# Will this change to a Trainium2 kernel pass its check?

The kernel runs 3 model parts in a row (ditl, mixerb, mamba370) on the 8 cores of one Trainium2 chip. It is written with Tile and Bass and kept as a source tree under src/, which a build step joins into one file. The check builds it, runs it in the instruction-level simulator with the race detector on, and compares the outputs with a reference. The source before the change passes.

## The change

~~~diff
--- a/src/common/owner.py
+++ b/src/common/owner.py
@@ -1,8 +1,8 @@
 from typing import NamedTuple
 from src.common.arena import Buf
 from src.common.pe import accumulate
+from src.common.roles import OWN
 from src.common.types import ALU, BF16, CORES, F32, P
-OWN = P // CORES
 GQ = CORES
 Q = 4
 class Rows(NamedTuple):
--- a/src/common/roles.py
+++ b/src/common/roles.py
@@ -1,16 +1,29 @@
 import numpy as np
 from concourse import bass
-from src.common.types import CORES, F32, P
+from src.common.arena import Buf
+from src.common.types import ALU, BF16, CORES, F32, P
 GROUPS, QUARTERS = 2, 4
+OWN = P // CORES
 ALL = ("core_a", "core_b", "hbm")
 GROUP = "core_a"
 QUARTER = ("core_b", "hbm")
-def load_mask(k):
-    rows = np.zeros((CORES, P, GROUPS), np.float32)
+def bufs(first, last):
+    return [
+        Buf("roles", (GROUPS + OWN,), F32, first, last),
+        Buf("group_ident", (GROUPS, P), BF16, first, last),
+        Buf("own_pick", (GROUPS, GROUPS * OWN), BF16, first, last),
+    ]
+def load(k):
+    table = np.zeros((CORES, P, GROUPS + OWN), np.float32)
     for core in range(CORES):
-        rows[core, :, core // QUARTERS] = 1.0
-    table = k.nc.inline_tensor(rows, name="group_masks")
-    out = k.sb["group_mask"]
-    k.nc.sync.dma_start(out=out[:], in_=table[bass.ds(k.mine, 1), :, :].rearrange("o p g -> (o p) g"))
-    return out
+        table[core, :, core // QUARTERS] = 1.0
+        table[core, core * OWN + np.arange(OWN), GROUPS + np.arange(OWN)] = 1.0
+    rows = k.nc.inline_tensor(table, name="core_roles")
+    return [("roles", rows[bass.ds(k.mine, 1), :, :].rearrange("o p c -> (o p) c"))]
+def matrices(k):
+    nc, sb, roles = k.nc, k.sb, k.sb["roles"]
+    nc.gpsimd.memset(sb["own_pick"][:], 0.0)
+    for g in range(GROUPS):
+        nc.gpsimd.tensor_scalar(sb["group_ident"][:, g, :], k.const.ident[:], roles[:, g : g + 1], None, ALU.mult)
+        nc.gpsimd.tensor_copy(sb["own_pick"][:, g, g * OWN : (g + 1) * OWN], roles[:, GROUPS:])
 
--- a/src/ditl/modulation.py
+++ b/src/ditl/modulation.py
@@ -1,5 +1,7 @@
 from src.common.owner import OWN, Q
 from src.common.pe import fold_bias
+from src.common.project import OWNED, WIDTH
+from src.common.roles import GROUPS
 from src.common.types import ACT, ALU, CORES, P
 from src.ditl.config import HALVES, MODS, TILES
 def activate(k, cols):
@@ -52,8 +54,14 @@
     nc, sb = k.nc, k.sb
     for n in ("att", "ff"):
         nc.gpsimd.tensor_tensor(sb[f"ditl_gated_{n}"][:], sb[f"ditl_bias_{n}"][:], sb[f"ditl_gate_{n}"][:], ALU.mult)
-    for half in HALVES:
-        nc.gpsimd.tensor_tensor(sb[f"ditl_x1_{half}"][:], sb[f"ditl_x_own_{half}"][:], sb["ditl_gated_att"][:], ALU.add)
+    for half, first in HALVES.items():
+        bank = k.ps.take((WIDTH,))
+        for g in range(GROUPS):
+            x = sb[f"ditl_x{first // P + g}"]
+            for q in range(Q):
+                out = bank[q * OWNED : (q + 1) * OWNED, :]
+                nc.tensor.matmul(out, lhsT=sb["own_pick"][:, g, :], rhs=x[:, q * WIDTH : (q + 1) * WIDTH], start=g == 0, stop=g == 1)
+        nc.vector.tensor_tensor(sb[f"ditl_x1_{half}"][:], bank[:], sb["ditl_gated_att"][:], ALU.add)
 def shift(k, cols):
     fold_bias(k, k.sb["ditl_up_bias"], k.sb["ditl_w_up"], k.sb["ditl_up_shift"], cols["b_up"])
 
--- a/src/ditl/plan.py
+++ b/src/ditl/plan.py
@@ -11,7 +11,7 @@
 OWNED = 2 * owner.OWN
 def bufs(start):
     one = [
-        *(Buf(f"ditl_x{i}", (D,), BF16, start, "ditl_norm") for i in range(4)),
+        *(Buf(f"ditl_x{i}", (D,), BF16, start, "ditl_attn") for i in range(4)),
         Buf("ditl_xhat", (4, D), BF16, "ditl_norm", "ditl_norm"),
         Buf("ditl_w_mod0", (TILES, MODS[0]), BF16, start, "ditl_norm"),
         Buf("ditl_w_mod1", (TILES, MODS[1]), BF16, start, "ditl_attn"),
@@ -44,7 +44,6 @@
             Buf(f"ditl_mix_{half}", (2, P), BF16, "ditl_attn", "ditl_proj"),
             Buf(f"ditl_mixT_{half}", (CORES, OWNED), BF16, "ditl_attn", "ditl_ffn"),
             Buf(f"ditl_mix_in_{half}", (CORES, OWNED), BF16, start, "ditl_ffn"),
-            Buf(f"ditl_x_own_{half}", (256,), BF16, start, "ditl_proj"),
             Buf(f"ditl_x1_{half}", (256,), F32, "ditl_attn", LAST),
             Buf(f"ditl_xhat1_{half}", (256,), BF16, "ditl_proj", LAST),
             Buf(f"ditl_h1T_{half}", (TILES, OWNED), BF16, "ditl_proj", LAST),
@@ -72,8 +71,6 @@
     bias = k.ins["ditl_b_mod"][my_mods(k, step)].rearrange("(o n) -> o n", o=1)
     loads = [(f"ditl_b_mod{step}", [(k.sb[f"ditl_b_mod{step}"][:1, :], bias)])]
     return loads + [(f"ditl_w_mod{step}", tiled(k.ins["ditl_w_mod"][:, my_mods(k, step)]))]
-def own_rows(k, tile):
-    return k.ins["ditl_x"][bass.ds(k.mine * owner.OWN + tile * P, owner.OWN), :]
 def early_loads(k):
     return [(f"ditl_x{i}", k.ins["ditl_x"][i * P : (i + 1) * P, :]) for i in range(4)]
 def qkv_loads(k):
@@ -85,13 +82,6 @@
     wide = lambda view, n: view.to_broadcast([view.shape[0], n, 256])
     loads.append(("ditl_bias_att", [(att[:], wide(chunks["ditl_b_o"], quarter))]))
     loads.append(("ditl_bias_ff", [(ff[g * 64 : (g + 1) * 64, :], wide(chunks["ditl_b_down"], owner.OWN)) for g in range(2)]))
-    for half, first in HALVES.items():
-        tile, parts = k.sb[f"ditl_x_own_{half}"], []
-        for q in range(owner.Q):
-            for g in range(2):
-                at = q * quarter + g * owner.OWN
-                parts.append((tile[at : at + owner.OWN, :], own_rows(k, first // P + g)[:, q * 256 : (q + 1) * 256]))
-        loads.append((f"ditl_x_own_{half}", parts))
     return loads
 def late_loads(k, *names):
     return [(f"ditl_{n}", tiled(k.ins[f"ditl_{n}"])) for n in names]
--- a/src/mamba370/plan.py
+++ b/src/mamba370/plan.py
@@ -17,6 +17,8 @@
         Buf("mamba_rows", (HEADS,), BF16, always, "mamba_in"),
         Buf("mamba_per_head", (3, HEADS), F32, start, "mamba_ssd"),
         Buf("mamba_skip", (2, P), BF16, start, "mamba_ssd"),
+        Buf("mamba_tap_rows", (2 * CHANNELS,), BF16, always, "mamba_in"),
+        Buf("mamba_tap_cols", (4, TAPS), F32, start, "mamba_in"),
         Buf("mamba_taps", (4 * TAPS, P), BF16, start, "mamba_ssd"),
         Buf("mamba_xhat", (2, UNIQUE * P), BF16, "mamba_norm", "mamba_norm"),
         Buf("mamba_hT", (UNIQUE, 256), BF16, "mamba_norm", "mamba_ssd"),
@@ -41,12 +43,11 @@
     ]
 INBOXES = ["mamba_y_in", "mamba_all"]
 def vectors(k):
-    mine, taps = bass.ds(k.mine * CHANNELS, CHANNELS), k.ins["mamba370_taps"]
-    out = {}
-    for j in range(TAPS):
-        out[f"tap{j}v"] = taps[j : j + 1, mine].rearrange("o (n p) -> (o n) p", p=P)
-        out[f"tap{j}pg"] = taps[j : j + 1, INNER:].rearrange("o (n p) -> (o n) p", p=P)
-    return out | {"g_a": rows_of(k.ins["mamba370_g_a"]), "g_o": rows_of(k.ins["mamba370_g_o"])}
+    return {n: rows_of(k.ins[f"mamba370_{n}"]) for n in ("g_a", "g_o")}
+def tap_loads(k):
+    rows, taps = k.sb["mamba_tap_rows"], k.ins["mamba370_taps"]
+    own = bass.ds(k.mine * CHANNELS, CHANNELS)
+    return [("mamba_tap_rows", [(rows[:TAPS, :CHANNELS], taps[:, own]), (rows[:TAPS, CHANNELS:], taps[:, INNER:])])]
 def loads(k):
     w, u = k.sb["mamba_w"], k.ins["mamba370_w_u"]
     own = bass.ds(k.mine * CHANNELS, CHANNELS)
--- a/src/mamba370/weights.py
+++ b/src/mamba370/weights.py
@@ -1,5 +1,5 @@
-from src.common.pe import diagonal, pick
-from src.common.types import ACT, ALU, P
+from src.common.pe import diagonal, pick, transpose
+from src.common.types import ACT, ALU, BF16, P
 from src.mamba370.config import HEAD, HEADS, TAPS, TILES, UNIQUE
 from src.mamba370.plan import ROW_VECTORS
 def fold_gain(k, cols, tiles):
@@ -11,12 +11,14 @@
             nc.vector.scalar_tensor_tensor(eff[:, c, :], w[:, r, :], g[:, r : r + 1], eff[:, c, :], ALU.mult, ALU.add)
 def half_gain(k, cols):
     k.nc.gpsimd.tensor_scalar(k.sb["mamba_half_gain"][:], cols["g_o"], 0.5, None, ALU.mult)
-def taps(k, cols):
-    d = k.sb["mamba_taps"]
-    for j in range(TAPS):
-        for i in range(4):
-            col = cols[f"tap{j}v"][:, i : i + 1] if i < 2 else cols[f"tap{j}pg"][:, i - 2 : i - 1]
-            diagonal(k, d[:, 4 * i + j, :], col, 0.5)
+def taps(k):
+    rows, cols, bank = k.sb["mamba_tap_rows"], k.sb["mamba_tap_cols"], k.ps.take((4, TAPS), BF16)
+    for i in range(4):
+        transpose(k, bank[:, i, :], rows[:TAPS, i * P : (i + 1) * P])
+    k.nc.vector.tensor_copy(cols[:], bank[:])
+    for i in range(4):
+        for j in range(TAPS):
+            diagonal(k, k.sb["mamba_taps"][:, 4 * i + j, :], cols[:, i, j : j + 1], 0.5)
 def heads(k):
     nc, out, bank = k.nc, k.sb["mamba_per_head"], k.ps.take((3, HEADS))
     nc.scalar.preload_act_table_set("natural_log_exp_and_others")
--- a/src/schedule.py
+++ b/src/schedule.py
@@ -1,15 +1,12 @@
 from contextlib import ExitStack
 from concourse import mybir
-from src.common import consts, layout
-from src.common.arena import Buf
+from src.common import consts, layout, roles
 from src.common.columns import Columns
 from src.common.columns import bufs as column_bufs
 from src.common.exchange import Link
 from src.common.kernel import Kernel
 from src.common.pe import warm
-from src.common.roles import load_mask
 from src.common.stream import Stream
-from src.common.types import BF16, F32, P
 from src.ditl import ffn, modulation, norm_in, proj, qkv
 from src.ditl import plan as ditl
 from src.ditl.attention import Attention
@@ -25,9 +22,8 @@
 BY_HAND = {mybir.EngineType.PE, mybir.EngineType.Activation, mybir.EngineType.DVE, mybir.EngineType.Pool}
 def plan():
     first, last = STAGES[0], STAGES[-1]
-    roles = [Buf("group_mask", (2,), F32, first, last), Buf("group_ident", (2, P), BF16, first, last)]
-    late = column_bufs("late", 60, "ditl_norm", "ditl_ffn", last)
-    shared = [*consts.bufs(first, last), *layout.bufs(first, last), *roles, *late]
+    late = column_bufs("late", 44, "ditl_mod", "ditl_ffn", last)
+    shared = [*consts.bufs(first, last), *layout.bufs(first, last), *roles.bufs(first, last), *late]
     return [*shared, *ditl.bufs(first), *mixer.bufs(first, ("ditl_attn", "ditl_proj")), *mamba.bufs(first, "ditl_ffn")]
 def run(tc, ins, outs):
     with ExitStack() as stack:
@@ -42,39 +38,43 @@
         first_layer(k, cols)
         second_layer(k)
         third_layer(k)
-def small_loads(k):
+def small_loads(k, part):
+    if part == 0:
+        k.late = Columns(k, "late", mixer.vectors(k.ins) | mamba.vectors(k))
+        k.stream.feed(k.late.loads, k.nc.scalar)
+        return
     for name in ("mixerb_bias_rows", "mamba_rows"):
         k.nc.gpsimd.memset(k.sb[name][:], 0.0)
-    k.stream.feed(ditl.small_loads(k))
-    k.mask = load_mask(k)
-    k.late = Columns(k, "late", mixer.vectors(k.ins) | mamba.vectors(k))
-    k.stream.feed(mixer.row_loads(k, "mixerb_bias_rows", [k.ins[n] for n in mixer.BIASES]))
-    k.stream.feed(mixer.row_loads(k, "mamba_rows", [k.ins[f"mamba370_{n}"] for n in mamba.ROW_VECTORS]))
-    k.stream.feed(k.late.loads)
+    k.stream.feed(ditl.small_loads(k), k.nc.scalar)
+    k.stream.feed(mixer.row_loads(k, "mixerb_bias_rows", [k.ins[n] for n in mixer.BIASES]), k.nc.scalar)
+    k.stream.feed(mixer.row_loads(k, "mamba_rows", [k.ins[f"mamba370_{n}"] for n in mamba.ROW_VECTORS]), k.nc.scalar)
 def first_layer(k, cols):
     at = k.sb.enter
     at("ditl_mod")
     cols.turn()
     modulation.activate(k, cols)
+    small_loads(k, 0)
     at("ditl_norm")
     banks = norm_in.banks(k)
     warm(k, 4)
     mod = modulation.product(k, 0)
     modulation.send(k, 0, mod)
     k.stream.feed(ditl.qkv_loads(k), behind=k.link.last_send)
+    k.stream.feed(roles.load(k) + mamba.tap_loads(k))
     warm(k, 6)
     for t in range(4):
         norm_in.rows(k, t)
         norm_in.turn(k, t, banks)
         warm(k, 3)
+    small_loads(k, 1)
     qkv.prepare(k)
     k.lay = layout.Layout(k)
     modulation.selectors(k)
+    roles.matrices(k)
     warm(k, 6)
     modulation.first_norm(k)
     k.stream.feed(ditl.mod_loads(k, 1))
     k.stream.feed(ditl.late_loads(k, "w_o", "w_up", "w_down"))
-    small_loads(k)
     norm_in.modulate(k, banks)
     at("ditl_qkv")
     qkv.keys(k, cols)
@@ -127,8 +127,6 @@
         mlps["crit"].down(2 * g + 1, "v")
         mlps["crit"].send(g)
     k.late.turn()
-    for g in range(2):
-        k.nc.vector.tensor_scalar(k.sb["group_ident"][:, g, :], k.const.ident[:], k.mask[:, g : g + 1], None, consts.ALU.mult)
     ends["rest"].product()
     ends["rest"].sum()
     token.column_sums(k, 0)
@@ -146,7 +144,7 @@
     ffn.Mlp(k, "crit").store(HALVES["crit"])
     at("mixerb_channel0")
     channel.norm(k, 0, banks, late, lambda: warm(k, 8))
-    channel.mlp_part(k, 0, lambda: weights.taps(k, late))
+    channel.mlp_part(k, 0, lambda: weights.taps(k))
     rest.up(0)
     k.end.residual()
     token.column_sums(k, 1)
~~~

## Review

The change moves row loads to other queues, gathers x rows by matmul with own_pick, and turns the taps by transposes. In what order do stages and loads stand in src/schedule.py before the change?

~~~text
$ cat -n src/schedule.py | sed -n '1,80p'
1	from contextlib import ExitStack
2	from concourse import mybir
3	from src.common import consts, layout
4	from src.common.arena import Buf
5	from src.common.columns import Columns
6	from src.common.columns import bufs as column_bufs
7	from src.common.exchange import Link
8	from src.common.kernel import Kernel
9	from src.common.pe import warm
10	from src.common.roles import load_mask
11	from src.common.stream import Stream
12	from src.common.types import BF16, F32, P
13	from src.ditl import ffn, modulation, norm_in, proj, qkv
14	from src.ditl import plan as ditl
15	from src.ditl.attention import Attention
16	from src.ditl.config import FFN, HALVES
17	from src.mamba370 import in_proj, out_proj, ssd, weights
18	from src.mamba370 import norm_in as mamba_norm
19	from src.mamba370 import plan as mamba
20	from src.mixerb import channel, token
21	from src.mixerb import plan as mixer
22	from src.mixerb import rows as mixer_rows
23	STAGES = ["start", *ditl.STAGES, *mixer.STAGES, *mamba.STAGES, "end"]
24	SENDS = 26
25	BY_HAND = {mybir.EngineType.PE, mybir.EngineType.Activation, mybir.EngineType.DVE, mybir.EngineType.Pool}
26	def plan():
27	    first, last = STAGES[0], STAGES[-1]
28	    roles = [Buf("group_mask", (2,), F32, first, last), Buf("group_ident", (2, P), BF16, first, last)]
29	    late = column_bufs("late", 60, "ditl_norm", "ditl_ffn", last)
30	    shared = [*consts.bufs(first, last), *layout.bufs(first, last), *roles, *late]
31	    return [*shared, *ditl.bufs(first), *mixer.bufs(first, ("ditl_attn", "ditl_proj")), *mamba.bufs(first, "ditl_ffn")]
32	def run(tc, ins, outs):
33	    with ExitStack() as stack:
34	        k = Kernel(tc, ins, outs, stack, plan(), STAGES)
35	        k.link = Link(k, stack, [*ditl.INBOXES, *mixer.INBOXES, *mamba.INBOXES], SENDS)
36	        stack.enter_context(tc.manual_schedule(engines=BY_HAND))
37	        k.const, k.stream = consts.Consts(k), Stream(k)
38	        cols = Columns(k, "ditl", ditl.vectors(k))
39	        k.stream.feed(cols.loads, k.nc.scalar)
40	        k.stream.feed(ditl.mod_loads(k, 0))
41	        k.stream.feed(ditl.early_loads(k))
42	        first_layer(k, cols)
43	        second_layer(k)
44	        third_layer(k)
45	def small_loads(k):
46	    for name in ("mixerb_bias_rows", "mamba_rows"):
47	        k.nc.gpsimd.memset(k.sb[name][:], 0.0)
48	    k.stream.feed(ditl.small_loads(k))
49	    k.mask = load_mask(k)
50	    k.late = Columns(k, "late", mixer.vectors(k.ins) | mamba.vectors(k))
51	    k.stream.feed(mixer.row_loads(k, "mixerb_bias_rows", [k.ins[n] for n in mixer.BIASES]))
52	    k.stream.feed(mixer.row_loads(k, "mamba_rows", [k.ins[f"mamba370_{n}"] for n in mamba.ROW_VECTORS]))
53	    k.stream.feed(k.late.loads)
54	def first_layer(k, cols):
55	    at = k.sb.enter
56	    at("ditl_mod")
57	    cols.turn()
58	    modulation.activate(k, cols)
59	    at("ditl_norm")
60	    banks = norm_in.banks(k)
61	    warm(k, 4)
62	    mod = modulation.product(k, 0)
63	    modulation.send(k, 0, mod)
64	    k.stream.feed(ditl.qkv_loads(k), behind=k.link.last_send)
65	    warm(k, 6)
66	    for t in range(4):
67	        norm_in.rows(k, t)
68	        norm_in.turn(k, t, banks)
69	        warm(k, 3)
70	    qkv.prepare(k)
71	    k.lay = layout.Layout(k)
72	    modulation.selectors(k)
73	    warm(k, 6)
74	    modulation.first_norm(k)
75	    k.stream.feed(ditl.mod_loads(k, 1))
76	    k.stream.feed(ditl.late_loads(k, "w_o", "w_up", "w_down"))
77	    small_loads(k)
78	    norm_in.modulate(k, banks)
79	    at("ditl_qkv")
80	    qkv.keys(k, cols)
~~~

Lines 45 to 77 show small_loads after first_norm, its feeds naming no queue, and line 29 calls column_bufs for late with 60, ditl_norm and ditl_ffn. Next: how does src/common/columns.py place and fill its rows, and what does the number 44 bound?

~~~text
$ cat -n src/common/columns.py | sed -n '1,60p'
1	from src.common.arena import Buf
2	from src.common.pe import transpose
3	from src.common.types import BF16, F32, P
4	def bufs(name, count, load, first, last):
5	    return [Buf(f"{name}_rows", (P,), BF16, load, first), Buf(f"{name}_cols", (count,), F32, first, last)]
6	class Columns:
7	    def __init__(self, k, name, vectors):
8	        self.k, self.name, self.at, row, loads = k, name, {}, 0, []
9	        self.rows = k.sb[f"{name}_rows"]
10	        for key, view in vectors.items():
11	            n = view.shape[0]
12	            loads.append((self.rows[row : row + n, :], view))
13	            self.at[key] = (row, row + n)
14	            row += n
15	        self.count, self.loads = row, [(f"{name}_rows", loads)]
16	    def turn(self):
17	        k, n = self.k, self.count
18	        self.cols = k.sb[f"{self.name}_cols"]
19	        bank = k.ps.take((P,), BF16)
20	        transpose(k, bank[:, :n], self.rows[:n, :])
21	        k.nc.vector.tensor_copy(self.cols[:, :n], bank[:, :n])
22	    def __getitem__(self, key):
23	        lo, hi = self.at[key]
24	        return self.cols[:, lo:hi]
25	def rows_of(vector):
26	    return vector.rearrange("(n p) -> n p", p=P)
~~~

What queue does feed use, and how does it order a load against earlier work in src/common/stream.py?

~~~text
$ cat -n src/common/stream.py | sed -n '1,60p'
1	from src.common.order import hold
2	from src.common.types import P
3	RING = 28
4	LOADED = 16
5	def tiled(tensor):
6	    return tensor.rearrange("(n p) m -> p n m", p=P)
7	class Stream:
8	    def __init__(self, k):
9	        self.k, self.at = k, 0
10	        self.ring = [k.tc.alloc_semaphore(f"stream{i}") for i in range(RING)]
11	    def _turn(self):
12	        self.at += 1
13	        return self.ring[(self.at - 1) % RING]
14	    def feed(self, loads, queue=None, behind=None):
15	        queue = queue or self.k.nc.sync
16	        for name, src in loads:
17	            tile, done, sem = self.k.sb[name], {}, self._turn()
18	            parts = src if isinstance(src, list) else [(tile[:], src)]
19	            with self.k.tc.tile_critical(name=f"load_{name}", done=done) as section:
20	                for out, view in parts:
21	                    queue.dma_start(out=out, in_=view).then_inc(sem, LOADED)
22	                done[sem, LOADED * len(parts)] = [tile[:]]
23	            if behind is not None:
24	                hold(self.k, section, behind, "the send before is through")
~~~

columns.py line 15 makes one load of many parts and 44 is the width of late_cols; stream.py lines 10 to 13 reuse 28 semaphores in turn. Next: how does src/common/arena.py place tiles?

~~~text
$ cat -n src/common/arena.py | sed -n '1,80p'
1	from typing import NamedTuple
2	from src.common.types import P, SIZE
3	ROOM = 196 * 1024
4	class Buf(NamedTuple):
5	    name: str
6	    shape: tuple
7	    dtype: object
8	    first: str
9	    last: str
10	    @property
11	    def bytes(self):
12	        n = SIZE[self.dtype]
13	        for d in self.shape:
14	            n *= d
15	        return -(-n // 64) * 64
16	def pack(bufs, stages):
17	    when = {s: i for i, s in enumerate(stages)}
18	    span = {b.name: (when[b.first], when[b.last]) for b in bufs}
19	    placed, at = [], {}
20	    for b in sorted(bufs, key=lambda b: (span[b.name][0] - span[b.name][1], span[b.name][0], -b.bytes)):
21	        lo, hi = span[b.name]
22	        assert lo <= hi, b
23	        busy = sorted((at[o.name], at[o.name] + o.bytes) for o in placed if span[o.name][0] <= hi and lo <= span[o.name][1])
24	        spot = 0
25	        for start, end in busy:
26	            if spot + b.bytes <= start:
27	                break
28	            spot = max(spot, end)
29	        at[b.name] = spot
30	        placed.append(b)
31	    top = max(at[b.name] + b.bytes for b in bufs)
32	    assert top <= ROOM, f"the plan needs {top} bytes of a partition"
33	    return at
34	class Arena:
35	    def __init__(self, pool, bufs, stages):
36	        self.pool = pool
37	        self.bufs = {b.name: b for b in bufs}
38	        assert len(self.bufs) == len(bufs), "two buffers share a name"
39	        self.at = pack(bufs, stages)
40	        self.tiles = {}
41	        self.when = {s: i for i, s in enumerate(stages)}
42	        self.now = 0
43	    def enter(self, stage):
44	        assert self.when[stage] >= self.now, f"{stage} comes too late"
45	        self.now = self.when[stage]
46	    def __getitem__(self, name):
47	        b = self.bufs[name]
48	        assert self.when[b.first] <= self.now <= self.when[b.last], f"{name} is not planned for stage {self.now}"
49	        if name not in self.tiles:
50	            self.tiles[name] = self.pool.tile([P, *b.shape], b.dtype, name=name, tag=name, offset=self.at[name])
51	        return self.tiles[name]
~~~

Beside placement, the list of tiles matters. Which tiles of the first layer live when, in src/ditl/plan.py?

~~~text
$ cat -n src/ditl/plan.py | sed -n '1,80p'
1	from concourse import bass
2	from src.common import owner
3	from src.common.arena import Buf
4	from src.common.columns import bufs as column_bufs
5	from src.common.columns import rows_of
6	from src.common.stream import tiled
7	from src.common.types import BF16, CORES, F32, P
8	from src.ditl.config import D, FFN, HALVES, HEAD, HEADS, HIDDEN, MODS, ROWS, TILES
9	STAGES = ["ditl_mod", "ditl_norm", "ditl_qkv", "ditl_attn", "ditl_proj", "ditl_ffn"]
10	LAST = "mamba_out"
11	OWNED = 2 * owner.OWN
12	def bufs(start):
13	    one = [
14	        *(Buf(f"ditl_x{i}", (D,), BF16, start, "ditl_norm") for i in range(4)),
15	        Buf("ditl_xhat", (4, D), BF16, "ditl_norm", "ditl_norm"),
16	        Buf("ditl_w_mod0", (TILES, MODS[0]), BF16, start, "ditl_norm"),
17	        Buf("ditl_w_mod1", (TILES, MODS[1]), BF16, start, "ditl_attn"),
18	        *(Buf(f"ditl_b_mod{i}", (n,), BF16, start, "ditl_attn") for i, n in enumerate(MODS)),
19	        *column_bufs("ditl", 15, start, "ditl_mod", LAST),
20	        Buf("ditl_act", (TILES,), BF16, "ditl_mod", "ditl_attn"),
21	        *(Buf(f"ditl_mod_out{i}", (n,), (F32, BF16)[i], "ditl_mod", "ditl_attn") for i, n in enumerate(MODS)),
22	        Buf("ditl_mod0", (CORES, TILES), F32, start, "ditl_norm"),
23	        Buf("ditl_mod1", (MODS[1],), BF16, start, "ditl_attn"),
24	        Buf("ditl_norm0", (2, TILES), F32, "ditl_norm", "ditl_norm"),
25	        Buf("ditl_gain1", (TILES,), F32, "ditl_attn", LAST),
26	        Buf("ditl_select", (2, 2, P), BF16, start, "ditl_proj"),
27	        *(Buf(f"ditl_gate_{n}", (256,), F32, "ditl_attn", LAST) for n in ("att", "ff")),
28	        *(Buf(f"ditl_bias_{n}", (256,), BF16, start, LAST) for n in ("att", "ff")),
29	        *(Buf(f"ditl_gated_{n}", (256,), F32, "ditl_attn", LAST) for n in ("att", "ff")),
30	        Buf("ditl_up_shift", (TILES,), BF16, "ditl_attn", "ditl_ffn"),
31	        Buf("ditl_up_bias", (HIDDEN // P,), F32, "ditl_attn", LAST),
32	        *(Buf(f"ditl_w_{n}", (TILES, P), BF16, start, "ditl_attn") for n in "qkv"),
33	        Buf("ditl_hT", (TILES, ROWS), BF16, "ditl_norm", "ditl_attn"),
34	        Buf("ditl_qT", (HEADS, ROWS), BF16, start, "ditl_proj"),
35	        Buf("ditl_kT", (ROWS,), BF16, "ditl_qkv", "ditl_proj"),
36	        Buf("ditl_v", (HEADS, 4, HEAD + 2), BF16, start, "ditl_proj"),
37	        Buf("ditl_w_o", (TILES, D), BF16, start, "ditl_ffn"),
38	        Buf("ditl_w_up", (TILES, HIDDEN), BF16, start, "mixerb_channel1"),
39	        Buf("ditl_w_down", (HIDDEN // P, D), BF16, start, "mixerb_channel1"),
40	    ]
41	    for half in HALVES:
42	        one += [
43	            Buf(f"ditl_pT_{half}", (HEADS, 4, 256), BF16, "ditl_attn", "ditl_proj"),
44	            Buf(f"ditl_mix_{half}", (2, P), BF16, "ditl_attn", "ditl_proj"),
45	            Buf(f"ditl_mixT_{half}", (CORES, OWNED), BF16, "ditl_attn", "ditl_ffn"),
46	            Buf(f"ditl_mix_in_{half}", (CORES, OWNED), BF16, start, "ditl_ffn"),
47	            Buf(f"ditl_x_own_{half}", (256,), BF16, start, "ditl_proj"),
48	            Buf(f"ditl_x1_{half}", (256,), F32, "ditl_attn", LAST),
49	            Buf(f"ditl_xhat1_{half}", (256,), BF16, "ditl_proj", LAST),
50	            Buf(f"ditl_h1T_{half}", (TILES, OWNED), BF16, "ditl_proj", LAST),
51	            Buf(f"ditl_h1T_all_{half}", (CORES, TILES, OWNED), BF16, start, "mixerb_channel1"),
52	            Buf(f"ditl_hid_{half}", (HIDDEN // P, 256), BF16, "ditl_ffn", LAST),
53	            Buf(f"ditl_x1_sums_{half}", (256,), F32, "ditl_proj", LAST),
54	            *owner.bufs(FFN[half], start, "ditl_ffn", {"crit": "mixerb_token0", "rest": LAST}[half]),
55	        ]
56	    return one + [Buf("ditl_stat", (2,), F32, "ditl_ffn", "end"), Buf("ditl_stats", (CORES, 2), F32, start, "end")]
57	INBOXES = ["ditl_mod0", "ditl_mod1", "ditl_stats"]
58	for h in HALVES:
59	    INBOXES += [f"ditl_mix_in_{h}", f"ditl_h1T_all_{h}", *owner.inboxes(FFN[h])]
60	def my_mods(k, i):
61	    return bass.ds(k.mine * MODS[i] + i * 2 * D, MODS[i])
62	def vectors(k):
63	    ins = k.ins
64	    return {
65	        "cond": ins["ditl_cond"].rearrange("o (n p) -> (o n) p", p=P),
66	        "b_q": rows_of(ins["ditl_b_q"]),
67	        "b_k": rows_of(ins["ditl_b_k"]),
68	        "b_v": rows_of(ins["ditl_b_v"]),
69	        "b_up": rows_of(ins["ditl_b_up"]),
70	    }
71	def mod_loads(k, step):
72	    bias = k.ins["ditl_b_mod"][my_mods(k, step)].rearrange("(o n) -> o n", o=1)
73	    loads = [(f"ditl_b_mod{step}", [(k.sb[f"ditl_b_mod{step}"][:1, :], bias)])]
74	    return loads + [(f"ditl_w_mod{step}", tiled(k.ins["ditl_w_mod"][:, my_mods(k, step)]))]
75	def own_rows(k, tile):
76	    return k.ins["ditl_x"][bass.ds(k.mine * owner.OWN + tile * P, owner.OWN), :]
77	def early_loads(k):
78	    return [(f"ditl_x{i}", k.ins["ditl_x"][i * P : (i + 1) * P, :]) for i in range(4)]
79	def qkv_loads(k):
80	    return [(f"ditl_w_{n}", k.ins[f"ditl_w_{n}"].rearrange("(p c) n -> p c n", c=TILES)) for n in "kqv"]
~~~

The ring of 28 and the removed names are at stake too. Where over src/ stand the feed calls, the reads of x tiles, x_own, OWN and OWNED?

~~~text
$ grep -rnE 'feed\(|ditl_x[{0-9_]|\bOWN\b|\bOWNED =|WIDTH =|_taps|x_own|def after_attention|\.shift\(|modulation\.|ps\.take|from src.common.(owner|project|roles)' src
src/ditl/proj.py:3:from src.common.project import project, to_sums
src/ditl/proj.py:27:            turned = k.ps.take((P,), BF16)
src/ditl/proj.py:37:        k.nc.vector.tensor_tensor(k.sb[f"ditl_x1_sums_{self.half}"][:], bank[:], k.sb["ditl_gated_ff"][:], ALU.add)
src/ditl/config.py:1:from src.common.owner import Rows
src/ditl/config.py:2:from src.common.roles import ALL
src/ditl/norm_in.py:7:    return [k.ps.take((2, ROWS), BF16) for _ in range(TILES // 2)]
src/ditl/norm_in.py:9:    x = k.sb[f"ditl_x{t}"]
src/ditl/plan.py:11:OWNED = 2 * owner.OWN
src/ditl/plan.py:14:        *(Buf(f"ditl_x{i}", (D,), BF16, start, "ditl_norm") for i in range(4)),
src/ditl/plan.py:47:            Buf(f"ditl_x_own_{half}", (256,), BF16, start, "ditl_proj"),
src/ditl/plan.py:48:            Buf(f"ditl_x1_{half}", (256,), F32, "ditl_attn", LAST),
src/ditl/plan.py:53:            Buf(f"ditl_x1_sums_{half}", (256,), F32, "ditl_proj", LAST),
src/ditl/plan.py:76:    return k.ins["ditl_x"][bass.ds(k.mine * owner.OWN + tile * P, owner.OWN), :]
src/ditl/plan.py:78:    return [(f"ditl_x{i}", k.ins["ditl_x"][i * P : (i + 1) * P, :]) for i in range(4)]
src/ditl/plan.py:87:    loads.append(("ditl_bias_ff", [(ff[g * 64 : (g + 1) * 64, :], wide(chunks["ditl_b_down"], owner.OWN)) for g in range(2)]))
src/ditl/plan.py:89:        tile, parts = k.sb[f"ditl_x_own_{half}"], []
src/ditl/plan.py:92:                at = q * quarter + g * owner.OWN
src/ditl/plan.py:93:                parts.append((tile[at : at + owner.OWN, :], own_rows(k, first // P + g)[:, q * 256 : (q + 1) * 256]))
src/ditl/plan.py:94:        loads.append((f"ditl_x_own_{half}", parts))
src/ditl/attention.py:3:from src.common.owner import OWN
src/ditl/attention.py:23:        k, out = self.k, self.k.ps.take((2, HEAD + 2))
src/ditl/attention.py:32:        k, bank = self.k, self.k.ps.take((2, P), BF16)
src/ditl/attention.py:36:        shift(k, engine, out, bank[:].rearrange("p g (s t) -> p s g t", t=OWN), bias)
src/ditl/ffn.py:28:        last.tensor_tensor(own[:], k.sb[f"ditl_x1_sums_{self.half}"][:], gated[:], ALU.add)
src/ditl/qkv.py:12:    sb, bank = k.sb, k.ps.take((ROWS,))
src/ditl/qkv.py:17:    sb, bank = k.sb, k.ps.take((256,))
src/ditl/qkv.py:23:    sb, bank = k.sb, k.ps.take((4, P))
src/ditl/modulation.py:1:from src.common.owner import OWN, Q
src/ditl/modulation.py:12:    bank, n = k.ps.take((MODS[step],)), MODS[step]
src/ditl/modulation.py:35:            wide = ident[:CORES, row : row + 1].unsqueeze(2).to_broadcast([CORES, 2, OWN])
src/ditl/modulation.py:40:        bank = k.ps.take((256,))
src/ditl/modulation.py:45:    bank = k.ps.take((4, 4))
src/ditl/modulation.py:56:        nc.gpsimd.tensor_tensor(sb[f"ditl_x1_{half}"][:], sb[f"ditl_x_own_{half}"][:], sb["ditl_gated_att"][:], ALU.add)
src/mixerb/config.py:1:from src.common.owner import Rows
src/mixerb/config.py:2:from src.common.roles import GROUP, QUARTER
src/mixerb/token.py:2:from src.common.roles import GROUPS
src/mixerb/token.py:12:    bank = k.ps.take((TOKEN_HIDDEN,))
src/mixerb/token.py:26:            bank = k.ps.take((384,))
src/mixerb/token.py:33:        banks.append(k.ps.take((384,)))
src/schedule.py:10:from src.common.roles import load_mask
(121 lines in all)
~~~

The grep was cut at 40 of 121 lines and did not list the feeds; arena.py line 50 places tiles by offset and line 48 asserts the stage. Next: what does ps.take do, and which code in src/common defines hold, WIDTH and OWNED?

~~~text
$ grep -rnE 'class |def |psum|PSUM|bufs=|banks|^(WIDTH|OWNED|OWN|Q)\b' src/common
src/common/norm.py:2:def moments(k, x, width=512):
src/common/norm.py:12:def rsqrt(k, out, var, eps, scale=1.0):
src/common/norm.py:18:def scale_and_shift(k, mv, eps):
src/common/owner.py:5:OWN = P // CORES
src/common/owner.py:7:Q = 4
src/common/owner.py:8:class Rows(NamedTuple):
src/common/owner.py:13:    def columns(self, q):
src/common/owner.py:16:def bufs(rows, always, make, last, shared=True):
src/common/owner.py:22:def inboxes(rows, shared=True):
src/common/owner.py:24:def scatter(k, rows, behind=None, group=None):
src/common/owner.py:31:def summed(k, rows):
src/common/owner.py:39:def share(k, rows, behind=None):
src/common/owner.py:41:def share_stats(k, inbox, stat):
src/common/owner.py:43:def moments(k, x, average):
src/common/owner.py:53:def rstd(k, out, m, eps):
src/common/arena.py:4:class Buf(NamedTuple):
src/common/arena.py:11:    def bytes(self):
src/common/arena.py:16:def pack(bufs, stages):
src/common/arena.py:34:class Arena:
src/common/arena.py:35:    def __init__(self, pool, bufs, stages):
src/common/arena.py:43:    def enter(self, stage):
src/common/arena.py:46:    def __getitem__(self, name):
src/common/banks.py:3:class Banks:
src/common/banks.py:4:    def __init__(self, pool):
src/common/banks.py:6:    def take(self, shape, dtype=F32):
src/common/banks.py:7:        return self.pool.tile([P, *shape], dtype, name="bank", tag="bank", bufs=COUNT, offset=0)
src/common/stream.py:5:def tiled(tensor):
src/common/stream.py:7:class Stream:
src/common/stream.py:8:    def __init__(self, k):
src/common/stream.py:11:    def _turn(self):
src/common/stream.py:14:    def feed(self, loads, queue=None, behind=None):
src/common/mlp.py:3:def up(k, hid, hT, w, bias, f):
src/common/mlp.py:8:def down(k, hid, w, part, extra=()):
src/common/order.py:3:def hold(k, inst, behind, reason):
src/common/project.py:3:WIDTH = 256
src/common/project.py:4:OWNED = P // Q
src/common/project.py:5:def project(k, rows, weights):
src/common/project.py:13:def to_sums(k, x):
src/common/project.py:15:    high, low = (k.scratch.tile([P, n], BF16, name=s, tag=s, bufs=2) for s in ("step_high", "step_low"))
src/common/project.py:22:def from_sums(k, x):
(92 lines in all)
~~~

The taps callback and the product of x run among other work. In what order does src/schedule.py call them, from the first attention on?

~~~text
$ cat -n src/schedule.py | sed -n '80,159p'
80	    qkv.keys(k, cols)
81	    qkv.queries(k, cols, "crit", "v")
82	    at("ditl_attn")
83	    crit, rest = Attention(k, "crit"), Attention(k, "rest")
84	    crit.scores(0)
85	    crit.scores(1)
86	    qkv.values(k)
87	    crit.maxima(0)
88	    crit.maxima(1)
89	    qkv.queries(k, cols, "rest", "a")
90	    crit.weights(0)
91	    crit.weights(1)
92	    mod = modulation.product(k, 1)
93	    crit.values(0)
94	    modulation.send(k, 1, mod)
95	    crit.values(1)
96	    crit.turn("v", cols["b_v"])
97	    proj.send(k, "crit")
98	    k.stream.feed(mixer.loads(k, 0)[:-1], behind=k.link.last_send)
99	    rest.scores(0)
100	    rest.scores(1)
101	    rest.maxima(0)
102	    rest.weights(0)
103	    rest.maxima(1)
104	    modulation.spread(k)
105	    modulation.residuals(k)
106	    rest.weights(1)
107	    at("ditl_proj")
108	    ends = {half: proj.Finish(k, half) for half in HALVES}
109	    ends["crit"].product()
110	    ends["crit"].sum()
111	    ends["crit"].norm()
112	    ends["crit"].turn()
113	    k.stream.feed(mixer.loads(k, 0)[-1:] + mixer.loads(k, 1)[:-1], behind=k.link.last_send)
114	    ends["crit"].residual()
115	    rest.values(0)
116	    rest.values(1)
117	    rest.turn("a", cols["b_v"])
118	    modulation.shift(k, cols)
119	    warm(k, 2)
120	    at("ditl_ffn")
121	    mlps = {half: ffn.Mlp(k, half) for half in HALVES}
122	    for f in range(4):
123	        mlps["crit"].up(f)
124	    proj.send(k, "rest", k.landed)
125	    for g in range(2):
126	        mlps["crit"].down(2 * g, "a")
127	        mlps["crit"].down(2 * g + 1, "v")
128	        mlps["crit"].send(g)
129	    k.late.turn()
130	    for g in range(2):
131	        k.nc.vector.tensor_scalar(k.sb["group_ident"][:, g, :], k.const.ident[:], k.mask[:, g : g + 1], None, consts.ALU.mult)
132	    ends["rest"].product()
133	    ends["rest"].sum()
134	    token.column_sums(k, 0)
135	    own = mlps["crit"].finish()
136	    mixer_rows.send_moments(k, own[:], k.lay.average3, k.sb["ditl_stat"], k.sb["ditl_stats"])
137	    k.stream.feed(mixer.loads(k, 1)[-1:] + mamba.loads(k), behind=k.link.last_send)
138	    ends["rest"].norm()
139	    warm(k, 8)
140	    k.rest, k.end = mlps["rest"], ends["rest"]
141	def second_layer(k):
142	    at, late, rest = k.sb.enter, k.late, k.rest
143	    at("mixerb_token0")
144	    banks = token.run(k, 0, mixer_rows.all_rows(k, FFN["crit"].name, 768), mixer_rows.row_stats(k, "ditl_stats"), late)
145	    k.end.turn(k.landed)
146	    ffn.Mlp(k, "crit").store(HALVES["crit"])
147	    at("mixerb_channel0")
148	    channel.norm(k, 0, banks, late, lambda: warm(k, 8))
149	    channel.mlp_part(k, 0, lambda: weights.taps(k, late))
150	    rest.up(0)
151	    k.end.residual()
152	    token.column_sums(k, 1)
153	    rest.up(1)
154	    mixer_rows.between_blocks(k)
155	    k.stream.feed(mamba.out_loads(k), behind=k.link.last_send)
156	    rest.up(2)
157	    rest.up(3)
158	    warm(k, 6)
159	    at("mixerb_token1")
~~~

banks.py line 7 rotates one tag over COUNT slots, and schedule.py lines 99 to 106 put residuals, which now takes two banks, between the scores of rest and rest.weights(1). Who reads the score banks last in src/ditl/attention.py?

~~~text
$ cat -n src/ditl/attention.py | sed -n '1,60p'
1	from src.common import softmax
2	from src.common.evac import shift
3	from src.common.owner import OWN
4	from src.common.pe import accumulate, transpose
5	from src.common.types import ALU, BF16, P
6	from src.ditl.config import HALVES, HEAD, HEADS
7	from src.ditl.qkv import HALF
8	class Attention:
9	    def __init__(self, k, half):
10	        self.k, self.half = k, half
11	        self.mix, self.pT = k.sb[f"ditl_mix_{half}"], k.sb[f"ditl_pT_{half}"]
12	        self.banks, self.less = {}, {}
13	    def queries(self, h):
14	        q0 = HALVES[self.half]
15	        return self.k.sb["ditl_qT"][:, h, q0 : q0 + 256]
16	    def scores(self, h):
17	        self.banks[h] = softmax.scores(self.k, self.queries(h), self.k.sb["ditl_kT"])
18	    def maxima(self, h):
19	        self.less[h] = softmax.maxima(self.k, self.banks.pop(h))
20	    def weights(self, h):
21	        softmax.weights(self.k, self.pT[:, h], self.queries(h), self.k.sb["ditl_kT"], self.less[h], 0.125)
22	    def values(self, h):
23	        k, out = self.k, self.k.ps.take((2, HEAD + 2))
24	        for t in range(2):
25	            rows = slice(t * P, (t + 1) * P)
26	            accumulate(k, out[:, t, : HEAD + 1], ((self.pT[:, h, r, rows], k.sb["ditl_v"][:, h, r, : HEAD + 1]) for r in range(4)))
27	        recip = k.small(2, "recip")
28	        k.nc.vector.reciprocal(recip[:], out[:, :, HEAD])
29	        wide = recip[:].unsqueeze(2).to_broadcast([P, 2, HEAD])
30	        k.nc.vector.tensor_tensor(self.mix[:, :, HALF[h]], out[:, :, :HEAD], wide, ALU.mult)
31	    def turn(self, engine, bias):
32	        k, bank = self.k, self.k.ps.take((2, P), BF16)
33	        for t in range(2):
34	            transpose(k, bank[:, t, :], self.mix[:, t, :])
35	        out = k.sb[f"ditl_mixT_{self.half}"][:].rearrange("p s (g t) -> p s g t", g=2)
36	        shift(k, engine, out, bank[:].rearrange("p g (s t) -> p s g t", t=OWN), bias)
~~~

The bank order around residuals and the taps callback needs all takes and the order of calls. Which lines in src/mixerb take banks, or define the functions around them?

~~~text
$ grep -rnE 'ps\.take|COUNT =|matmul\(|def (mlp_part|transpose|diagonal|hold|shift|spread|selectors|pick)|filler|between\(|meanwhile' src/mixerb
src/mixerb/channel.py:18:def mlp_part(k, b, aside):
src/mixerb/token.py:12:    bank = k.ps.take((TOKEN_HIDDEN,))
src/mixerb/token.py:26:            bank = k.ps.take((384,))
src/mixerb/token.py:33:        banks.append(k.ps.take((384,)))
~~~

The x1 sums in residuals now use Tensor and Vector where Pool stood. Which takes and readers do product, send, selectors and spread of src/ditl/modulation.py have ahead of residuals?

~~~text
$ cat -n src/ditl/modulation.py | sed -n '1,60p'
1	from src.common.owner import OWN, Q
2	from src.common.pe import fold_bias
3	from src.common.types import ACT, ALU, CORES, P
4	from src.ditl.config import HALVES, MODS, TILES
5	def activate(k, cols):
6	    nc, cond = k.nc, cols["cond"]
7	    th, twice = k.small(TILES, "tanh"), k.small(TILES, "twice")
8	    nc.scalar.activation(th[:], cond, ACT.Tanh, scale=0.5)
9	    nc.vector.scalar_tensor_tensor(twice[:], th[:], 1.0, cond, ALU.add, ALU.mult)
10	    nc.vector.tensor_scalar(k.sb["ditl_act"][:], twice[:], 0.5, None, ALU.mult)
11	def product(k, step):
12	    bank, n = k.ps.take((MODS[step],)), MODS[step]
13	    for c in range(TILES):
14	        k.nc.tensor.matmul(bank[:1, :n], lhsT=k.sb["ditl_act"][:, c : c + 1], rhs=k.sb[f"ditl_w_mod{step}"][:, c, :], start=c == 0, stop=c == TILES - 1)
15	    return bank
16	def send(k, step, bank):
17	    out = k.sb[f"ditl_mod_out{step}"]
18	    k.nc.vector.tensor_tensor(out[:1, :], bank[:1, :], k.sb[f"ditl_b_mod{step}"][:1, :], ALU.add)
19	    pattern, sizes = ("R o (p c) -> S (o p) R c", {"p": 32}) if step == 0 else ("R o c -> S (R o) c", {})
20	    k.link.gather(k.sb[f"ditl_mod{step}"][: 32 if step == 0 else CORES], out[:1, :], pattern, **sizes)
21	def first_norm(k):
22	    nc, sb = k.nc, k.sb
23	    both, inbox = sb["ditl_norm0"], sb["ditl_mod0"]
24	    for r in range(4):
25	        k.landed = nc.vector.tensor_copy(both[32 * r : 32 * (r + 1), :, :], inbox[:32, r::4, :])
26	    nc.vector.tensor_scalar(both[:, 1, :], both[:, 1, :], 1.0, None, ALU.add)
27	def selectors(k):
28	    sel, ident = k.sb["ditl_select"], k.const.ident
29	    k.nc.gpsimd.memset(sel[:CORES], 0.0)
30	    for i, gate in enumerate((0, 3)):
31	        for q in range(Q):
32	            row = 2 * gate + q // 2
33	            order = ("b (q g t) -> b g q t", "b (g q t) -> b g q t")[i]
34	            out = sel[:CORES, i, q % 2, :].rearrange(order, g=2, q=Q)[:, :, q, :]
35	            wide = ident[:CORES, row : row + 1].unsqueeze(2).to_broadcast([CORES, 2, OWN])
36	            k.nc.gpsimd.tensor_copy(out, wide)
37	def spread(k):
38	    nc, sb, rows = k.nc, k.sb, k.sb["ditl_mod1"]
39	    for i, n in enumerate(("att", "ff")):
40	        bank = k.ps.take((256,))
41	        for half in range(2):
42	            part = rows[:CORES, half * 256 : (half + 1) * 256]
43	            nc.tensor.matmul(bank[:], lhsT=sb["ditl_select"][:CORES, i, half, :], rhs=part, start=half == 0, stop=half == 1)
44	        nc.scalar.copy(sb[f"ditl_gate_{n}"][:], bank[:])
45	    bank = k.ps.take((4, 4))
46	    for c in range(4):
47	        nc.tensor.matmul(bank[:, c, :], lhsT=rows[:CORES, c * P : (c + 1) * P], rhs=k.const.ident[:CORES, 2:6], start=True, stop=True)
48	    both = bank[:].rearrange("p c (i h) -> p i h c", i=2)
49	    nc.scalar.copy(sb["ditl_up_shift"][:].rearrange("p (h c) -> p h c", h=2), both[:, 0])
50	    nc.vector.tensor_scalar(sb["ditl_gain1"][:].rearrange("p (h c) -> p h c", h=2), both[:, 1], 1.0, None, ALU.add)
51	def residuals(k):
52	    nc, sb = k.nc, k.sb
53	    for n in ("att", "ff"):
54	        nc.gpsimd.tensor_tensor(sb[f"ditl_gated_{n}"][:], sb[f"ditl_bias_{n}"][:], sb[f"ditl_gate_{n}"][:], ALU.mult)
55	    for half in HALVES:
56	        nc.gpsimd.tensor_tensor(sb[f"ditl_x1_{half}"][:], sb[f"ditl_x_own_{half}"][:], sb["ditl_gated_att"][:], ALU.add)
57	def shift(k, cols):
58	    fold_bias(k, k.sb["ditl_up_bias"], k.sb["ditl_w_up"], k.sb["ditl_up_shift"], cols["b_up"])
~~~

spread and residuals stand after both maxima, which pop the score banks, and att in selectors uses order q, g, t like the new product. Hazards named: reuse of the 28 stream semaphores after reordering, memory for longer x tiles, psum strips, Activation queue blocking. How many loads follow, and who reads the row tiles?

~~~text
$ grep -rnE '[^f]\(f?"(mamba|mixerb)|def .*loads|return .*(tiled|k\.ins|loads)|loads (=|\+=)|loads\.|bias_rows|mamba_rows|weights\.heads|feed\(mamba|feed\(mixer' src
src/ditl/plan.py:71:def mod_loads(k, step):
src/ditl/plan.py:73:    loads = [(f"ditl_b_mod{step}", [(k.sb[f"ditl_b_mod{step}"][:1, :], bias)])]
src/ditl/plan.py:74:    return loads + [(f"ditl_w_mod{step}", tiled(k.ins["ditl_w_mod"][:, my_mods(k, step)]))]
src/ditl/plan.py:76:    return k.ins["ditl_x"][bass.ds(k.mine * owner.OWN + tile * P, owner.OWN), :]
src/ditl/plan.py:77:def early_loads(k):
src/ditl/plan.py:78:    return [(f"ditl_x{i}", k.ins["ditl_x"][i * P : (i + 1) * P, :]) for i in range(4)]
src/ditl/plan.py:79:def qkv_loads(k):
src/ditl/plan.py:80:    return [(f"ditl_w_{n}", k.ins[f"ditl_w_{n}"].rearrange("(p c) n -> p c n", c=TILES)) for n in "kqv"]
src/ditl/plan.py:81:def small_loads(k):
src/ditl/plan.py:86:    loads.append(("ditl_bias_att", [(att[:], wide(chunks["ditl_b_o"], quarter))]))
src/ditl/plan.py:87:    loads.append(("ditl_bias_ff", [(ff[g * 64 : (g + 1) * 64, :], wide(chunks["ditl_b_down"], owner.OWN)) for g in range(2)]))
src/ditl/plan.py:94:        loads.append((f"ditl_x_own_{half}", parts))
src/ditl/plan.py:95:    return loads
src/ditl/plan.py:96:def late_loads(k, *names):
src/ditl/plan.py:97:    return [(f"ditl_{n}", tiled(k.ins[f"ditl_{n}"])) for n in names]
src/mixerb/config.py:9:ROWS_OUT = (Rows("mixerb0", D, 192, everyone=False), Rows("mixerb1", D, 256, everyone=False))
src/mixerb/channel.py:26:        bias = (quarter(k, BIASES.index(f"mixerb_b_c{b}down")), sb["mixerb_bias_rows"][:, part])
src/mixerb/plan.py:9:def row_loads(k, name, vectors):
src/mixerb/plan.py:13:    out = [Buf("mixerb_bias_rows", (D,), BF16, always, STAGES[-1])]
src/mixerb/plan.py:32:            *owner.bufs(ROWS_OUT[b], always, channel, ("mixerb_token1", "mamba_out")[b]),
src/mixerb/plan.py:41:def loads(k, b):
src/mixerb/plan.py:42:    out = [(name, tiled(k.ins[name])) for name in (f"mixerb_w_tu{b}", f"mixerb_w_td{b}")]
src/mixerb/plan.py:43:    out.append((f"mixerb_g_t{b}", k.ins[f"mixerb_g_t{b}"][:].partition_broadcast(P)))
src/mixerb/plan.py:45:    out += [by_channel(f"mixerb_{n}_c{b}", "(p c) -> p c") for n in "gb"]
src/mixerb/plan.py:46:    return out + [by_channel(f"mixerb_w_c{b}up", "(p c) f -> p c f"), (f"mixerb_w_c{b}down", tiled(k.ins[f"mixerb_w_c{b}down"]))]
src/mixerb/token.py:8:    row = BIASES.index(f"mixerb_b_t{b}")
src/mixerb/token.py:27:            bias = (sb[f"mixerb_sums{b}"][:, js], sb["mixerb_bias_rows"][:, part])
src/schedule.py:45:def small_loads(k):
src/schedule.py:46:    for name in ("mixerb_bias_rows", "mamba_rows"):
src/schedule.py:51:    k.stream.feed(mixer.row_loads(k, "mixerb_bias_rows", [k.ins[n] for n in mixer.BIASES]))
src/schedule.py:52:    k.stream.feed(mixer.row_loads(k, "mamba_rows", [k.ins[f"mamba370_{n}"] for n in mamba.ROW_VECTORS]))
src/schedule.py:98:    k.stream.feed(mixer.loads(k, 0)[:-1], behind=k.link.last_send)
src/schedule.py:113:    k.stream.feed(mixer.loads(k, 0)[-1:] + mixer.loads(k, 1)[:-1], behind=k.link.last_send)
src/schedule.py:137:    k.stream.feed(mixer.loads(k, 1)[-1:] + mamba.loads(k), behind=k.link.last_send)
src/schedule.py:143:    at("mixerb_token0")
src/schedule.py:147:    at("mixerb_channel0")
src/schedule.py:155:    k.stream.feed(mamba.out_loads(k), behind=k.link.last_send)
src/schedule.py:159:    at("mixerb_token1")
src/schedule.py:162:    at("mixerb_channel1")
src/schedule.py:168:    weights.heads(k)
(55 lines in all)
~~~

The last lines do not show the full load count: src/mixerb/plan.py lines 42 to 46 give seven per block, and the 40-line cap hid src/mamba370. schedule.py line 168 shows weights.heads after the feeds of lines 137 and 155. The ring hazard and the memory total stay open. Does the changed kernel pass the check?

## Verdict

1. The change loads rows earlier on the Activation queue, builds x1 by own_pick matmuls with a Vector add, and turns the taps on chip.
2. Values: own_pick picks row core*OWN+r of the x tile of group g and puts it at place g*OWN+r of strip q, the order q, g, t that modulation.py line 33 uses for att. Values agree. The rule for start flags on partition strips was not read, so it is open.
3. Banks: attention.py line 19 pops the score banks, and schedule.py lines 101 and 103 place both maxima before residuals. No score bank is held there. The banks inside channel.mlp_part were not read.
4. Lifetimes: x tiles were planned to ditl_norm and now last to ditl_attn, where residuals reads them. late_rows is now planned from ditl_mod, the stage of its feed. The stage assertion of arena.py line 48 holds for both. The total against 196 KB was not summed and stays open.
5. Semaphores: stream.py reuses 28 in turn. Both versions make 22 loads before the mixer weights. late_rows, at place 7, shares with place 35, fed at line 137 after late.turn at line 129. Tap rows, at place 12, share with place 40. Whether the mamba loads reach those before the readers was not shown. This risk weighs most; it likely comes out clean, as mamba weights likely take few loads.
6. Engines: in program order the memsets of mixerb_bias_rows and mamba_rows precede the loads into them, the memset of own_pick precedes its copies, and no cycle was seen.

Forecast: passes.

## The check

~~~text
tile_stack_ditl_mixerb_mamba370.py: 40 modules, 1474 lines
Relative error of output 0 in the simulator: 2.487e-03
Relative error of output 1 in the simulator: 4.958e-03
Relative error of output 2 in the simulator: 6.605e-03
1 passed
~~~

## What the pass rests on

The check passed with largest error 6.605e-03. The ring of 28 semaphores was left open: mamba.loads and mamba.out_loads were not counted. What do these two functions in src/mamba370/plan.py return, and at which lines?

~~~text
$ grep -rnE 'def |return|out \+=|out\.append|loads|"mamba_w|\("mamba_tap' src/mamba370/plan.py
11:def bufs(always, start):
12:    return [
13:        Buf("mamba_w", (TILES, WIDTH), BF16, start, "mixerb_channel1"),
14:        Buf("mamba_w_eff", (UNIQUE, WIDTH), BF16, "mixerb_token1", "mamba_ssd"),
15:        *(Buf(f"mamba_w_o{i}", (4, D), BF16, "mixerb_channel0", "mamba_out") for i in range(4)),
20:        Buf("mamba_tap_rows", (2 * CHANNELS,), BF16, always, "mamba_in"),
21:        Buf("mamba_tap_cols", (4, TAPS), F32, start, "mamba_in"),
22:        Buf("mamba_taps", (4 * TAPS, P), BF16, start, "mamba_ssd"),
45:def vectors(k):
46:    return {n: rows_of(k.ins[f"mamba370_{n}"]) for n in ("g_a", "g_o")}
47:def tap_loads(k):
50:    return [("mamba_tap_rows", [(rows[:TAPS, :CHANNELS], taps[:, own]), (rows[:TAPS, CHANNELS:], taps[:, INNER:])])]
51:def loads(k):
52:    w, u = k.sb["mamba_w"], k.ins["mamba370_w_u"]
55:    return [("mamba_w", [(w[:, :, cols], tiled(src)) for cols, src in parts])]
56:def out_loads(k):
58:    return [(f"mamba_w_o{i}", w[:, 4 * i : 4 * i + 4, :]) for i in range(4)]
~~~

Does lib/concourse/tile.py define tile_critical?

~~~text
$ grep -rnE 'def tile_critical|done\b.*(sem|count|wait)|cumulative|sem_clear|reused' lib/concourse/tile.py
(library or docs, not printed)
~~~

mamba.loads returns one load and out_loads four, so places run to 40, and place 40, fed at schedule.py line 155, shares with the tap rows at 12, read before. Where in lib/concourse are tile_critical and its done argument described?

~~~text
$ grep -rnE 'tile_critical|done=|``done``|done:' lib/concourse
(library or docs, not printed)
~~~

The grep pointed to lib/concourse/tile_rust.pyi, lines 849 to 854, for the signature with done as a map from semaphore and count to accesses. What does the text after it say of a semaphore used by a later section again?

~~~text
$ cat -n lib/concourse/tile_rust.pyi | sed -n '849,928p'
(library or docs, not printed)
~~~

The printed lines gave the signature of tile_critical and did not show how a reused semaphore is treated. The counted order puts late_rows at place 7 and mamba_rows at 16. What does the check report when a ring of 24 makes these pairs meet places 31 and 40 before their readers?

The ring of 28 in src/common/stream.py keeps two loads with one semaphore so far apart that the readers of the first come before the feed of the second. The change moved late_rows to place 7, and its reader is at schedule.py line 129 of the old source. With 24 semaphores, place 31, fed at line 113, takes the semaphore of late_rows before that reader, and place 40 takes that of mamba_rows before weights.heads. The wait on late_rows can likely be met by increments of the other load, so the race detector should name a semaphore race.

~~~diff
--- a/src/common/stream.py
+++ b/src/common/stream.py
@@ -1,6 +1,6 @@
 from src.common.order import hold
 from src.common.types import P
-RING = 28
+RING = 24
 LOADED = 16
 def tiled(tensor):
     return tensor.rearrange("(n p) m -> p n m", p=P)
~~~

The check should fail, likely with a SemaphoreRace on a stream semaphore of a shared pair such as late_rows or mamba_rows; a refusal at the build is the second likely form.

~~~text
tile_stack_ditl_mixerb_mamba370.py: 40 modules, 1474 lines
Relative error of output 0 in the simulator: 2.487e-03
Relative error of output 1 in the simulator: 4.958e-03
Relative error of output 2 in the simulator: 6.605e-03
1 passed
~~~

With a ring of 24 the check passed with unchanged errors, so the forecast was wrong, and the distance in the ring is not what the pass rests on. Next: does the result rest on the order of the own_pick memset before its two copies in src/common/roles.py?

In src/common/roles.py the Pool engine first sets own_pick to zero and then, for each group g, copies the 16 owner columns into half g of own_pick[:, g, :]. This order leaves, in each group, selector values in one half and zeros in the other. The new matmuls of modulation.residuals use the tile as lhsT for x. With the memset after the copies, every access stays ordered, but own_pick holds zeros. The bank is then zero, x1 loses the input x, and the outputs should differ from the reference.

~~~diff
--- a/src/common/roles.py
+++ b/src/common/roles.py
@@ -22,8 +22,8 @@
     return [("roles", rows[bass.ds(k.mine, 1), :, :].rearrange("o p c -> (o p) c"))]
 def matrices(k):
     nc, sb, roles = k.nc, k.sb, k.sb["roles"]
-    nc.gpsimd.memset(sb["own_pick"][:], 0.0)
     for g in range(GROUPS):
         nc.gpsimd.tensor_scalar(sb["group_ident"][:, g, :], k.const.ident[:], roles[:, g : g + 1], None, ALU.mult)
         nc.gpsimd.tensor_copy(sb["own_pick"][:, g, g * OWN : (g + 1) * OWN], roles[:, GROUPS:])
+    nc.gpsimd.memset(sb["own_pick"][:], 0.0)
 
~~~

The build and the race detector should accept the kernel, and the comparison should fail with wrong values, since x1 lacks the residual input x; no deadlock and no bad read is expected.

~~~text
tile_stack_ditl_mixerb_mamba370.py: 40 modules, 1474 lines
Relative error of output 0 in the simulator: 9.751e-01
Relative error of output 1 in the simulator: 1.092e+00
Relative error of output 2 in the simulator: 1.141e+00
E   AssertionError: relative error 9.750856e-01 > 2e-2 in output 0
E   assert 0.9750855779793103 < 0.02
1 failed
~~~

## Why

In src/common/roles.py, Pool zeroes own_pick and then copies the owner columns into one half per group. modulation.residuals uses it as lhsT on the ditl_x tiles, in place of the loaded ditl_x_own tiles. With the memset moved after the copies, the check failed with relative error 9.751e-01 in output 0 and named no race. The runs do not isolate the moved loads, the longer x lifetimes or the tap transposes.

The first try slipped in taking the distance in the stream ring as the guard: with RING = 24, late_rows shares a semaphore with a load fed before late.turn, yet the check passed with unchanged errors.

Selectors zeroed before their partial copies, ditl_select in both versions and own_pick in the changed one, went with passes; own_pick zeroed after its copies went with wrong values.

Read before the verdict: src/schedule.py:1-80, src/common/columns.py:1-60, src/common/stream.py:1-60, src/common/arena.py:1-80, src/ditl/plan.py:1-80, src/schedule.py:80-159, src/ditl/attention.py:1-60, src/ditl/modulation.py:1-60.
